# Will this change to a Trainium2 kernel pass its check?

The kernel runs 3 model parts in a row (siglip, confl, internlm) on the 8 cores of one Trainium2 chip. It is written with Tile and Bass and kept as a source tree under src/, which a build step joins into one file. The check builds it, runs it in the instruction-level simulator with the race detector on, and compares the outputs with a reference. The source before the change passes.

## The change

~~~diff
--- a/src/common/stream.py
+++ b/src/common/stream.py
@@ -1,25 +1,23 @@
-RINGS = {"sp": 16, "act": 12}
+RING = 16
 class Stream:
     def __init__(self, tc):
-        self.tc = tc
-        self.queue = {"sp": tc.nc.sync, "act": tc.nc.scalar}
-        self.ring = {q: [tc.alloc_semaphore(f"load_{q}{i}") for i in range(n)] for q, n in RINGS.items()}
-        self.turn = dict.fromkeys(RINGS, 0)
-    def load(self, tile, parts, queue="sp"):
-        sem = self.ring[queue][self.turn[queue] % RINGS[queue]]
-        self.turn[queue] += 1
+        self.tc, self.turn = tc, 0
+        self.ring = [tc.alloc_semaphore(f"load{i}") for i in range(RING)]
+    def load(self, tile, parts):
+        sem = self.ring[self.turn % RING]
+        self.turn += 1
         with self.tc.tile_critical(done={(sem, 16 * len(parts)): [tile[:]]}):
             for out, src in parts:
-                self.queue[queue].dma_start(out=out, in_=src).then_inc(sem, 16)
+                self.tc.nc.sync.dma_start(out=out, in_=src).then_inc(sem, 16)
     def whole(self, *items):
         for tile, src in items:
             self.load(tile, [(tile[:], src)])
-    def rows(self, rows, parts, queue="sp"):
+    def rows(self, rows, parts):
         at, items = 0, []
         for vec, n, w in parts:
             items.append((rows[at : at + n, 0:w], vec.rearrange("(a b) -> a b", b=w)))
             at += n
-        self.load(rows, items, queue)
+        self.load(rows, items)
     def after(self, tile):
         sync = self.tc.nc.sync
         sync.keepalive_nop([sync.lower_ap(tile[:])])
--- a/src/siglip/load.py
+++ b/src/siglip/load.py
@@ -5,14 +5,14 @@
 def first(e):
     s, i, x = e.sg, e.ins, e.ins["siglip_x"]
     e.stream.whole(*[(t, x[n * 128 : (n + 1) * 128, :]) for n, t in enumerate(s.xin)])
-    e.stream.load(s.ga16, [(s.ga16[:, n, :], i["siglip_" + v].rearrange("(p j) -> p j", j=K)) for n, v in enumerate(("g_a", "b_a"))], "act")
+    runs = "(p j) f -> p j f"
+    e.stream.load(s.wqkv, [(s.wqkv[:, :, j * 144 : (j + 1) * 144], i["siglip_w_" + n].rearrange(runs, j=K)) for j, n in enumerate("qkv")])
+    e.stream.load(s.ga16, [(s.ga16[:, n, :], i["siglip_" + v].rearrange("(p j) -> p j", j=K)) for n, v in enumerate(("g_a", "b_a"))])
+    e.nc.gpsimd.memset(s.rows[:], 0.0)
+    e.nc.vector.memset(s.qk[:], 0.0)
     full = [(i["siglip_" + n][:], 9, 128) for n in ("g_a", "b_a", "b_o", "g_m", "b_m", "b_down", "b_v")]
     up = i["siglip_b_up"]
-    e.nc.gpsimd.memset(s.rows[:], 0.0)
-    e.nc.vector.memset(s.qk[:], 0.0)
-    e.stream.rows(s.rows, [*full, (up[0:512], 4, 128), (up[512:538], 1, 26), (i["siglip_b_q"][:], 2, 72), (i["siglip_b_k"][:], 2, 72)], "act")
-    runs = "(p j) f -> p j f"
-    e.stream.load(s.wqkv, [(s.wqkv[:, :, j * 144 : (j + 1) * 144], i["siglip_w_" + n].rearrange(runs, j=K)) for j, n in enumerate("qkv")])
+    e.stream.rows(s.rows, [*full, (up[0:512], 4, 128), (up[512:538], 1, 26), (i["siglip_b_q"][:], 2, 72), (i["siglip_b_k"][:], 2, 72)])
 def vectors(e):
     s = e.sg
     e.nc.vector.tensor_copy(s.ga[:], s.ga16[:])
~~~

## Review

The diff folds two load rings (16 on sync, 12 on scalar) into one ring of 16 on sync and moves the wqkv load ahead of ga16 and rows. Which lines of src/ call the stream's load, whole, rows or after, and which of them still name a queue?

~~~text
$ grep -rnE 'stream\b|RINGS|"act"|Stream' src
src/main.py:4:from src.common.stream import Stream
src/main.py:23:        self.stream = Stream(tc)
src/schedule.py:22:    e.stream.after(e.sg.mixr)
src/schedule.py:29:    e.stream.after(e.sg.hall1)
src/schedule.py:44:    e.stream.after(e.cf.hall1)
src/schedule.py:54:    e.stream.after(e.cf.hall1)
src/schedule.py:64:    e.stream.after(e.cf.mixr)
src/schedule.py:76:    e.stream.after(e.cf.hall1)
src/schedule.py:81:    e.stream.after(e.cf.recv2)
src/internlm/cache.py:6:        e.stream.whole((e.il.KT[c], past[c * 1024 : c * 1024 + 1024, :].rearrange("(p j) e -> p j e", j=RUN)))
src/internlm/cache.py:28:    e.stream.whole(*[(e.il.V[c], past[:, c * 32 : c * 32 + 32, :]) for c in chunks])
src/internlm/load.py:2:from src.common.stream import blocks
src/internlm/load.py:4:    e.stream.rows(e.il.rows, [(e.ins["internlm_g_a"][:], 16, 128)])
src/internlm/load.py:9:    e.stream.whole(*[(t, e.ins["internlm_" + n][:, :].to_broadcast([128, 64])) for n, t in (("cos", s.cos), ("sin", s.sin))])
src/internlm/load.py:12:    e.stream.load(s.wqkv, [(s.wqkv[:, :, a : a + w], blocks(i["internlm_w_" + n])) for n, a, w in (("q", 0, 256), ("k", 256, 128), ("v", 384, 128))])
src/internlm/load.py:14:    e.stream.whole((e.il.wo, blocks(e.ins["internlm_w_o"])))
src/common/stream.py:1:RINGS = {"sp": 16, "act": 12}
src/common/stream.py:2:class Stream:
src/common/stream.py:5:        self.queue = {"sp": tc.nc.sync, "act": tc.nc.scalar}
src/common/stream.py:6:        self.ring = {q: [tc.alloc_semaphore(f"load_{q}{i}") for i in range(n)] for q, n in RINGS.items()}
src/common/stream.py:7:        self.turn = dict.fromkeys(RINGS, 0)
src/common/stream.py:9:        sem = self.ring[queue][self.turn[queue] % RINGS[queue]]
src/common/consts.py:38:    e.stream.whole((e.c.edge, nc.inline_tensor(table, name="edges")[bass.ds(pid, 1), :].to_broadcast([128, 2])))
src/confl/load.py:4:from src.common.stream import blocks
src/confl/load.py:9:    e.stream.rows(s.rows, [(i["confl_" + n][:], 8, 128) for n in VEC])
src/confl/load.py:11:    e.stream.rows(s.rows2, [(i["confl_" + n][:], r, 128) for n, r in VEC2])
src/confl/load.py:12:    e.stream.load(s.rows3, [(s.rows3[0:120, :], i["confl_taps"].rearrange("j (k p) -> (j k) p", p=128))])
src/confl/load.py:13:    e.stream.load(s.cst, [(s.cst[:, n, :, :], i["confl_" + c].rearrange("(t p) f -> p t f", p=128)) for n, c in enumerate(("cos", "sin"))])
src/confl/load.py:47:    e.stream.whole((s.f1up, blocks(i["confl_w_f1up"])), (s.f1down, blocks(i["confl_w_f1down"])))
src/confl/load.py:50:    e.stream.load(s.wqkv, [(s.wqkv[:, :, j * 128 : (j + 1) * 128], blocks(i["confl_w_" + n])) for j, n in enumerate("qkv")])
src/confl/load.py:52:    e.stream.whole((e.cf.wo, blocks(e.ins["confl_w_o"])))
src/confl/load.py:55:    e.stream.whole((w, blocks(e.ins["confl_w_pw1"])[:, 4 * half : 4 * half + 4, :]))
src/confl/load.py:57:    e.stream.whole((e.cf.pw2, blocks(e.ins["confl_w_pw2"])))
src/confl/load.py:60:    e.stream.whole((s.f2up, blocks(i["confl_w_f2up"])), (s.f2down, blocks(i["confl_w_f2down"])))
src/siglip/load.py:3:from src.common.stream import blocks
src/siglip/load.py:7:    e.stream.whole(*[(t, x[n * 128 : (n + 1) * 128, :]) for n, t in enumerate(s.xin)])
src/siglip/load.py:8:    e.stream.load(s.ga16, [(s.ga16[:, n, :], i["siglip_" + v].rearrange("(p j) -> p j", j=K)) for n, v in enumerate(("g_a", "b_a"))], "act")
src/siglip/load.py:13:    e.stream.rows(s.rows, [*full, (up[0:512], 4, 128), (up[512:538], 1, 26), (i["siglip_b_q"][:], 2, 72), (i["siglip_b_k"][:], 2, 72)], "act")
src/siglip/load.py:15:    e.stream.load(s.wqkv, [(s.wqkv[:, :, j * 144 : (j + 1) * 144], i["siglip_w_" + n].rearrange(runs, j=K)) for j, n in enumerate("qkv")])
src/siglip/load.py:24:    e.stream.whole((s.wo, blocks(i["siglip_w_o"])))
(42 lines in all)
~~~

Only siglip/load.py lines 8 and 13 pass the queue name "act" among the printed call lines, though two of the 42 lines are cut. From the after calls at schedule.py lines 22 and 29: in what order does the schedule issue loads, waits and compute around first and vectors?

~~~text
$ cat -n src/schedule.py | sed -n '1,60p'
1	from src.common import consts
2	from src.common.order import keep_warm
3	from src.confl import attn as cf_attn, conv, ffn as cf_ffn, load as cf_load, out as cf_out, proj as cf_proj, qkv as cf_qkv
4	from src.internlm import attn as il_attn, cache, load as il_load, out as il_out, qkv as il_qkv
5	from src.siglip import attn as sg_attn, ffn as sg_ffn, load as sg_load, norm_in, proj as sg_proj, qkv as sg_qkv
6	def siglip(e):
7	    sg_load.first(e)
8	    e.pid_dve, e.pid_pool = e.nc.vector.partition_id(), e.nc.gpsimd.partition_id()
9	    keep_warm(e, 5, 14)
10	    norm_in.norm_in(e)
11	    sg_load.vectors(e)
12	    sg_load.weights(e)
13	    cf_load.rows(e)
14	    il_load.rows(e)
15	    consts.edges(e)
16	    cf_load.weights_ffn1(e)
17	    sg_qkv.qkv(e)
18	    sg_attn.attention(e)
19	    sg_proj.residual_in(e)
20	    sg_ffn.prepare(e)
21	    keep_warm(e, 6, 18)
22	    e.stream.after(e.sg.mixr)
23	    cache.load_keys(e, range(0, 8))
24	    sg_proj.project(e)
25	    cf_load.vectors(e)
26	    il_load.vectors(e)
27	    cf_load.rotary(e)
28	    cf_ffn.prepare(e, "f1", e.cf.f1up, 6)
29	    e.stream.after(e.sg.hall1)
30	    cf_load.weights_qkv(e)
31	    cache.load_values(e, range(0, 2))
32	    cf_load.diagonals(e, range(0, 1))
33	    keep_warm(e, 7, 6)
34	    sg_ffn.up(e)
35	    cf_load.diagonals(e, range(1, 2))
36	    sg_ffn.down(e)
37	    cf_qkv.prepare(e)
38	    keep_warm(e, 6, 5)
39	    sg_ffn.total(e)
40	def confl(e):
41	    cf_ffn.norm_first(e)
42	    cf_load.diagonals(e, range(2, 5))
43	    keep_warm(e, 7, 22)
44	    e.stream.after(e.cf.hall1)
45	    cf_load.weights_out(e)
46	    il_load.angles(e)
47	    cf_ffn.first(e)
48	    cf_load.diagonals(e, range(5, 8))
49	    keep_warm(e, 6, 8)
50	    cf_ffn.total(e)
51	    cf_qkv.normed(e)
52	    cf_qkv.halo(e)
53	    keep_warm(e, 7, 12)
54	    e.stream.after(e.cf.hall1)
55	    cf_load.weights_pw1(e, 0)
56	    cf_load.weights_pw1(e, 1)
57	    cf_load.weights_pw2(e)
58	    cf_qkv.qkv(e)
59	    cf_attn.attention(e)
60	    cf_proj.window(e)
~~~

The call lines place both act loads in siglip/load.py, a file of the diff. Which instructions, in the whole file, write or read rows, ga16, qk and wqkv, and on which engines do they stand?

~~~text
$ cat -n src/siglip/load.py | sed -n '1,60p'
1	from concourse import bass, mybir
2	from src.common import consts
3	from src.common.stream import blocks
4	from src.siglip.config import K, SCALE
5	def first(e):
6	    s, i, x = e.sg, e.ins, e.ins["siglip_x"]
7	    e.stream.whole(*[(t, x[n * 128 : (n + 1) * 128, :]) for n, t in enumerate(s.xin)])
8	    e.stream.load(s.ga16, [(s.ga16[:, n, :], i["siglip_" + v].rearrange("(p j) -> p j", j=K)) for n, v in enumerate(("g_a", "b_a"))], "act")
9	    full = [(i["siglip_" + n][:], 9, 128) for n in ("g_a", "b_a", "b_o", "g_m", "b_m", "b_down", "b_v")]
10	    up = i["siglip_b_up"]
11	    e.nc.gpsimd.memset(s.rows[:], 0.0)
12	    e.nc.vector.memset(s.qk[:], 0.0)
13	    e.stream.rows(s.rows, [*full, (up[0:512], 4, 128), (up[512:538], 1, 26), (i["siglip_b_q"][:], 2, 72), (i["siglip_b_k"][:], 2, 72)], "act")
14	    runs = "(p j) f -> p j f"
15	    e.stream.load(s.wqkv, [(s.wqkv[:, :, j * 144 : (j + 1) * 144], i["siglip_w_" + n].rearrange(runs, j=K)) for j, n in enumerate("qkv")])
16	def vectors(e):
17	    s = e.sg
18	    e.nc.vector.tensor_copy(s.ga[:], s.ga16[:])
19	    consts.columns(e, 7, s.cols, s.rows, 72)
20	    e.nc.vector.tensor_scalar(s.cols[:, 68:70], s.cols[:, 68:70], SCALE, None, op0=mybir.AluOpType.mult)
21	def weights(e):
22	    s, i = e.sg, e.ins
23	    down = i["siglip_w_down"]
24	    e.stream.whole((s.wo, blocks(i["siglip_w_o"])))
25	    pid = e.nc.sync.partition_id()
26	    e.stream.whole((s.xo, i["siglip_x"][bass.ds(pid * 64, 64), :]), (s.wup, blocks(i["siglip_w_up"])))
27	    e.stream.load(s.wdown, [(s.wdown[:, 0:4, :], blocks(down[0:512, :])), (s.wdown[0:26, 4, :], down[512:538, :])])
~~~

siglip/load.py shows wqkv already on sync, line 15, and two memsets, which the diff puts behind the wqkv and ga16 loads and ahead of the rows load; schedule.py line 8 puts partition_id after first. How does the stream choose a semaphore for each load?

~~~text
$ cat -n src/common/stream.py | sed -n '1,40p'
1	RINGS = {"sp": 16, "act": 12}
2	class Stream:
3	    def __init__(self, tc):
4	        self.tc = tc
5	        self.queue = {"sp": tc.nc.sync, "act": tc.nc.scalar}
6	        self.ring = {q: [tc.alloc_semaphore(f"load_{q}{i}") for i in range(n)] for q, n in RINGS.items()}
7	        self.turn = dict.fromkeys(RINGS, 0)
8	    def load(self, tile, parts, queue="sp"):
9	        sem = self.ring[queue][self.turn[queue] % RINGS[queue]]
10	        self.turn[queue] += 1
11	        with self.tc.tile_critical(done={(sem, 16 * len(parts)): [tile[:]]}):
12	            for out, src in parts:
13	                self.queue[queue].dma_start(out=out, in_=src).then_inc(sem, 16)
14	    def whole(self, *items):
15	        for tile, src in items:
16	            self.load(tile, [(tile[:], src)])
17	    def rows(self, rows, parts, queue="sp"):
18	        at, items = 0, []
19	        for vec, n, w in parts:
20	            items.append((rows[at : at + n, 0:w], vec.rearrange("(a b) -> a b", b=w)))
21	            at += n
22	        self.load(rows, items, queue)
23	    def after(self, tile):
24	        sync = self.tc.nc.sync
25	        sync.keepalive_nop([sync.lower_ap(tile[:])])
26	def blocks(ap):
27	    return ap.rearrange("(k p) f -> p k f", p=128)
~~~

Siglip/load.py lines 8 to 15 use tiles s.rows, s.qk, s.ga16 and s.wqkv, and lines 7 to 27 give the load order without the number of xin tiles. Where in src/ are these tiles placed and used?

~~~text
$ grep -rnE 'ga16|\bxin\b|s\.qk\b|sg\.qk\b|s\.rows\b|sg\.rows|"qk"|"rows"|"wqkv"|s\.wqkv' src
src/internlm/plan.py:3:    "rows": (MID + 11520, [128, 128], BF),
src/internlm/plan.py:7:    "wqkv": (W_A + 32768, [128, 16, 512], BF),
src/internlm/load.py:12:    e.stream.load(s.wqkv, [(s.wqkv[:, :, a : a + w], blocks(i["internlm_w_" + n])) for n, a, w in (("q", 0, 256), ("k", 256, 128), ("v", 384, 128))])
src/internlm/qkv.py:7:    done = {(ac, 8): aps(s.wqkv, s.cols, s.tmp), (dv, 8): aps(s.wqkv, s.cols, s.tmp, *s.w)}
src/internlm/qkv.py:13:            nc.scalar.activation(tmp, s.wqkv[:, 8 + k, :], AF.Copy, scale=s.cols[:, 8 + k : 9 + k]).then_inc(ac, 1)
src/internlm/qkv.py:15:            nc.vector.scalar_tensor_tensor(s.w[k][:], s.wqkv[:, k, :], s.cols[:, k : k + 1], tmp, op0=OP.mult, op1=OP.add).then_inc(dv, 1)
src/common/attn.py:70:        (ss, 8): aps(*tensors["qk"]) + banks(e, 0, 1), (tt, 8): aps(P, e.c.ident_b) + banks(e, 2, 3), (mx, 8): aps(tensors["small"]) + banks(e, 0, 1),
src/confl/attn.py:29:        "qk": [s.q0, s.q1, s.k], "small": s.small, "send": [s.mixs],
src/confl/plan.py:4:    "rows": (MID + 8448, [128, 128], BF),
src/confl/plan.py:17:    "wqkv": (W_C, [128, K, 384], BF),
src/confl/load.py:9:    e.stream.rows(s.rows, [(i["confl_" + n][:], 8, 128) for n in VEC])
src/confl/load.py:16:    consts.columns(e, 7, s.cols, s.rows, 128)
src/confl/load.py:50:    e.stream.load(s.wqkv, [(s.wqkv[:, :, j * 128 : (j + 1) * 128], blocks(i["confl_w_" + n])) for j, n in enumerate("qkv")])
src/confl/qkv.py:18:    fold.fold(e, s.wqkv, K, spans, vec(s, "g_a"), s.b16[:, c : c + 8], 5, {"b16": s.b16, "cols": [s.cols, s.cols2]})
src/confl/qkv.py:30:        (pe, 5): aps(s.wqkv, s.hall0, s.hall1, e.c.rotT, s.qraw) + banks(e, 3, 4, 5, 6, 7), (pe, 6): aps(e.c.ones_b) + banks(e, 2), (ac, 3): aps(s.qraw, s.vT, s.cols2) + banks(e, 3, 4, 5),
src/confl/qkv.py:37:                    lhsT = s.wqkv[:, 4 * half + k, i * 128 : (i + 1) * 128]
src/siglip/norm_in.py:10:    xin, dve = s.xin, nc.vector
src/siglip/norm_in.py:20:            op = dve.bn_stats(bn(t)[:, 6 * j : 6 * j + 6], xin[t][:, j * 384 : (j + 1) * 384])
src/siglip/norm_in.py:42:        dve.tensor_scalar(s.xn[:, t, :], xin[t][:], col(t, 3), col(t, 2), op0=OP.mult, op1=OP.add).then_inc(dv, 1)
src/siglip/norm_in.py:44:        (dv, 18): aps(s.xn, *xin, s.small), (ac, 4): aps(s.xn, xin[2], xin[3], s.small), (po, 4): aps(e.c.mhalf, s.small),
src/siglip/norm_in.py:49:            nc.scalar.activation(s.xn[:, t, :], xin[t][:], AF.Copy, accum_out=sums(t, 0)).then_inc(ac, 1)
src/siglip/norm_in.py:52:            nc.scalar.activation(s.xn[:, t, :], xin[t][:], AF.Square, bias=col(t, 0), accum_out=sums(t, 1)).then_inc(ac, 1)
src/siglip/attn.py:16:                op = nc.tensor.matmul(ps, lhsT=s.wqkv[:, k, 3 * DH : 4 * DH], rhs=s.hT[:, k, :], start=k == 0, stop=k == K - 1)
src/siglip/attn.py:19:            nc.scalar.activation(s.qk[0:DH, 3, :], ps, AF.Identity, bias=s.cols[0:DH, 71:72]).then_inc(self.sem, 1)
src/siglip/attn.py:26:                        ps[:, j, :, :].rearrange("p h e -> p (h e)"), lhsT=s.hT[:, k, t * 128 : (t + 1) * 128], rhs=s.wqkv[:, k, 288:432], start=k == 0, stop=k == K - 1
src/siglip/attn.py:36:    q = [s.qk[:, h, :] for h in range(2)]
src/siglip/attn.py:37:    k = [s.qk[:, 2 + h, :] for h in range(2)]
src/siglip/attn.py:44:        "qk": [s.qk], "small": s.small, "send": [s.mixs],
src/siglip/attn.py:45:        "fill": {(fill.pe, 3): aps(s.wqkv, s.hT) + banks(e, 4, 5, 6), (fill.sem, 5): aps(s.qk, s.v, s.cols) + banks(e, 4, 5, 6)},
src/siglip/plan.py:4:    "rows": (MID + 8192, [128, 128], BF),
src/siglip/plan.py:7:    "wqkv": (W_A, [128, K, 432], BF),
src/siglip/plan.py:11:    **{f"xin{t}": (ACT + 2304 * t, [128, 1152], BF) for t in range(4)},
src/siglip/plan.py:14:    "qk": (ACT + 27648, [128, 4, 512], BF),
src/siglip/plan.py:23:    "ga16": (ACT + 51424, [128, 2, K], BF),
src/siglip/load.py:7:    e.stream.whole(*[(t, x[n * 128 : (n + 1) * 128, :]) for n, t in enumerate(s.xin)])
src/siglip/load.py:8:    e.stream.load(s.ga16, [(s.ga16[:, n, :], i["siglip_" + v].rearrange("(p j) -> p j", j=K)) for n, v in enumerate(("g_a", "b_a"))], "act")
src/siglip/load.py:11:    e.nc.gpsimd.memset(s.rows[:], 0.0)
src/siglip/load.py:12:    e.nc.vector.memset(s.qk[:], 0.0)
src/siglip/load.py:13:    e.stream.rows(s.rows, [*full, (up[0:512], 4, 128), (up[512:538], 1, 26), (i["siglip_b_q"][:], 2, 72), (i["siglip_b_k"][:], 2, 72)], "act")
src/siglip/load.py:15:    e.stream.load(s.wqkv, [(s.wqkv[:, :, j * 144 : (j + 1) * 144], i["siglip_w_" + n].rearrange(runs, j=K)) for j, n in enumerate("qkv")])
(48 lines in all)
~~~

The load method in the diff hands a count of 16 per part to tile_critical through done. Where in the library is tile_critical defined?

~~~text
$ grep -rnE 'tile_critical|done=|done:' lib/concourse
(library or docs, not printed)
~~~

stream.py lines 9 to 13 pick a ring slot by turn, and the library grep pointed to tile_rust.pyi line 849 for tile_critical with done at 854. What does that declaration say of which engine waits, of counts reused, and of writers of the same tile before it?

~~~text
$ cat -n lib/concourse/tile_rust.pyi | sed -n '845,924p'
(library or docs, not printed)
~~~

The tile grep gave siglip/plan.py lines 4, 7, 11, 14 and 23 for rows, wqkv, xin, qk and ga16. The hazards are reuse of a ring slot, shared bytes, wqkv loaded earlier, and sync order. What whole byte ranges do the siglip tiles take?

~~~text
$ cat -n src/siglip/plan.py | sed -n '1,50p'
1	from src.common.arena import ACT, BF, CONST, F32, MID, W_A, W_B
2	from src.siglip.config import K, W
3	PLAN = {
4	    "rows": (MID + 8192, [128, 128], BF),
5	    "cols": (CONST + 1824, [128, 72], F32),
6	    "b16": (CONST + 5920, [128, 9], BF),
7	    "wqkv": (W_A, [128, K, 432], BF),
8	    "wo": (W_A + 7776, [128, K, 1152], BF),
9	    "wup": (W_A + 28512, [128, K, 538], BF),
10	    "wdown": (W_A + 38208, [128, 5, 1152], BF),
11	    **{f"xin{t}": (ACT + 2304 * t, [128, 1152], BF) for t in range(4)},
12	    "xn": (ACT + 9216, [128, 4, 1152], BF),
13	    "hT": (ACT + 18432, [128, K, 512], BF),
14	    "qk": (ACT + 27648, [128, 4, 512], BF),
15	    "v": (ACT + 31744, [128, 4, 2, 73], BF),
16	    "P": (ACT + 32928, [128, 3, 512], BF),
17	    "PT": (ACT + 36000, [128, 2, 4, 512], BF),
18	    "small": (ACT + 44192, [128, 80], F32),
19	    "mixs": (ACT + 44512, [64, 8, 144], BF),
20	    "mixr": (ACT + 46816, [64, 8, 144], BF),
21	    "xo": (ACT + 49120, [64, 1152], BF),
22	    "mixT": (ACT, [128, K, W], BF),
23	    "ga16": (ACT + 51424, [128, 2, K], BF),
24	    "ga": (ACT + 51488, [128, 2, K], F32),
25	    "x1": (ACT + 1152, [128, K, W], F32),
26	    "xb": (ACT + 3456, [128, K, W], F32),
27	    "rall": (ACT + 5760, [128, 8, W], F32),
28	    "sq": (ACT + 8064, [128, K, W], BF),
29	    "hall0": (ACT + 9216, [128, 8, 4 * W], BF),
30	    "hall1": (ACT + 13312, [128, 8, 5 * W], BF),
31	    "h0": (ACT + 18432, [128, 4, W], BF),
32	    "h1": (ACT + 18944, [128, 5, W], BF),
33	    **{f"hid{m}": (ACT + 19584 + 1024 * m, [128, 512], BF) for m in range(5)},
34	    "xm": (ACT + 24704, [128, K, W], BF),
35	    **{f"send{i}": (ACT + 27648 + 3072 * i, [128, 8, 192], BF) for i in range(3)},
36	    **{f"recv{i}": (ACT + 36864 + 3072 * i, [128, 8, 192], BF) for i in range(3)},
37	    "yT": (ACT + 47264, [128, K, W], BF),
38	    "yn": (W_B, [128, 576], BF),
39	    "yall": (MID + 16384, [128, 8, 576], BF),
40	}
41	ARRIVALS = ("mixr", "hall0", "hall1", "rall", "recv0", "recv1", "recv2", "yall")
~~~

The Stream grep gave consts.py line 38, an edge load after il_load.rows on schedule.py line 15, and load.py line 19 calls consts.columns on rows. Which engines does columns use, and what stands around the edge load?

~~~text
$ cat -n src/common/consts.py | sed -n '1,60p'
1	import numpy as np
2	from concourse import bass, mybir
3	from src.common.arena import BF, F32, CONST
4	OP = mybir.AluOpType
5	PLAN = {
6	    "ident_b": (CONST + 0, [128, 128], BF),
7	    "ident_f": (CONST + 256, [128, 128], F32),
8	    "ones_f": (CONST + 768, [128, 128], F32),
9	    "ones_b": (CONST + 1280, [128, 128], BF),
10	    "edge": (CONST + 1536, [128, 2], F32),
11	    "rotT": (CONST + 1568, [128, 128], BF),
12	    "rs": (CONST + 2112, [128, 80], F32),
13	    "mhalf": (CONST + 5632, [128, 4], F32),
14	    "eps": (CONST + 6048, [128, 2], F32),
15	    "scrap": (CONST + 6080, [128, 2], F32),
16	}
17	def build(e):
18	    nc, c = e.nc, e.c
19	    nc.gpsimd.memset(c.mhalf[:], -0.5)
20	    nc.gpsimd.memset(c.ones_f[:], 1.0)
21	    nc.gpsimd.affine_select(
22	        c.ident_f[:], c.ones_f[:], pattern=[[-1, 128]], compare_op=OP.is_equal, fill=0.0, base=0, channel_multiplier=1
23	    )
24	    nc.gpsimd.tensor_copy(c.ident_b[:], c.ident_f[:])
25	    nc.gpsimd.memset(c.ones_b[:], 1.0)
26	    nc.gpsimd.memset(c.eps[:, 0:1], 1e-6)
27	    nc.gpsimd.memset(c.eps[:, 1:2], 1e-5)
28	    nc.gpsimd.memset(c.scrap[:], 1.0)
29	    for h in (0, 64):
30	        lo, hi = slice(h, h + 32), slice(h + 32, h + 64)
31	        nc.gpsimd.tensor_scalar(c.rotT[:, lo], c.ident_f[:, hi], -1.0, None, op0=OP.mult)
32	        nc.gpsimd.tensor_copy(c.rotT[:, hi], c.ident_f[:, lo])
33	def edges(e):
34	    nc = e.nc
35	    table = np.ones((8, 2), np.float32)
36	    table[0, 0] = table[7, 1] = 0.0
37	    pid = nc.sync.partition_id()
38	    e.stream.whole((e.c.edge, nc.inline_tensor(table, name="edges")[bass.ds(pid, 1), :].to_broadcast([128, 2])))
39	def columns(e, bank, cols, rows, n):
40	    nc, ps = e.nc, e.A.bf(bank, n)
41	    pe, dv = e.sem["pe"], e.sem["dv"]
42	    with e.tc.tile_critical(done={(pe, 1): [rows[:], e.c.ident_b[:], e.A.bank[bank][:]], (dv, 1): [cols[:], e.A.bank[bank][:]]}):
43	        nc.tensor.transpose(ps, rows[0:n, :], e.c.ident_b[0:n, 0:n]).then_inc(pe, 1)
44	        nc.vector.wait_ge(pe, 1)
45	        nc.vector.tensor_copy(cols[:, 0:n], ps).then_inc(dv, 1)
~~~

The library stub gave only the signature of tile_critical; plan.py puts ga16 at ACT+51424, clear of xo at ACT+49120, and columns waits on pe at 1. From done in stream.py line 11: which docs lines say how a handed-over semaphore is cleared and used again?

~~~text
$ grep -rnE 'done=|\bdone\b.*(semaphore|section|clear|count)|(reuse|re-use|again|cleared|clears).*(semaphore|section)|(semaphore|section).*(reuse|again|cleared|clears)' docs
(library or docs, not printed)
~~~

The docs grep gave, among others, lines of 02-tile.md between 118 and 172; by line 147 a value listed in done is relative to the semaphore's count where its section begins, and several sections may use one semaphore. What do those lines demand of the entry wait, of two sections on one semaphore and of a DMA that increments it?

~~~text
$ cat -n docs/trainium-docs/programming-models/02-tile.md | sed -n '116,176p'
(library or docs, not printed)
~~~

For sections with done and their listed semaphores, lines 147 to 157 of 02-tile.md give added entry counts, waits for earlier work on body tensors and increments held until the previous count completes. Tiles over MID+8192, hand-set orders and sync instructions are still open. Which lines of src/ place MID tiles, handshake, allocate semaphores or use sync directly?

~~~text
$ grep -rnE '\(MID|alloc_sbuf|alloc_semaphore|handshake|nc\.sync|manual|issue_after|barrier|scalar\.dma|Context\(' src
src/main.py:32:    with tc.manual_schedule():
src/internlm/plan.py:3:    "rows": (MID + 11520, [128, 128], BF),
src/internlm/plan.py:31:    "tmp": (MID + 25600, [128, 2, 512], F32),
src/internlm/out.py:26:    e.X.on_first(mybir.EngineType.SP, lambda: nc.sync.dma_start(out=e.outs[2][:, :], in_=s.yall[:].rearrange("p r f -> p (r f)")))
src/common/proj.py:71:            e.nc.sync.dma_start(out=out[:, c * F : (c + 1) * F].rearrange("(r p) f -> p r f", p=64), in_=every[64 * c : 64 * c + 64, :, :])
src/common/arena.py:21:        self.slab = nc.alloc_sbuf_tensor("slab", [128, TOTAL + 32], mybir.dt.uint8)
src/common/arena.py:27:        return self.nc.alloc_sbuf_tensor_at(name, list(shape), dtype, offset=BASE + offset)
src/common/stream.py:5:        self.queue = {"sp": tc.nc.sync, "act": tc.nc.scalar}
src/common/stream.py:6:        self.ring = {q: [tc.alloc_semaphore(f"load_{q}{i}") for i in range(n)] for q, n in RINGS.items()}
src/common/stream.py:24:        sync = self.tc.nc.sync
src/common/order.py:10:    return {n: tc.alloc_semaphore(n) for n in SEMS}
src/common/consts.py:37:    pid = nc.sync.partition_id()
src/confl/plan.py:4:    "rows": (MID + 8448, [128, 128], BF),
src/confl/plan.py:6:    "rows3": (MID + 8704, [128, 128], BF),
src/confl/plan.py:7:    "cst": (MID + 8960, [128, 2, 4, 32], BF),
src/confl/plan.py:8:    "rep": (MID + 9472, [128, 2, 4, 128], BF),
src/confl/plan.py:24:    **{f"diag{k}": (MID + 3840 * k, [128, 15, 128], BF) for k in range(8)},
src/confl/plan.py:69:    "zall": (MID, [128, 2, K * W], BF),
src/confl/plan.py:70:    "yall": (MID + 8192, [128, 8, 512], BF),
src/siglip/plan.py:4:    "rows": (MID + 8192, [128, 128], BF),
src/siglip/plan.py:39:    "yall": (MID + 16384, [128, 8, 576], BF),
src/siglip/load.py:25:    pid = e.nc.sync.partition_id()
~~~

The last grep showed manual_schedule at main.py line 32, one direct alloc_sbuf_tensor_at call in arena.py, and MID tiles over siglip's rows: confl yall at line 70 and diag2 at line 24. Other cores' writes into these bytes, and what stands ahead of the memset on GpSimd besides consts.build, were not read. Does the changed kernel pass the check?

## Verdict

1. The change folds two rings into 16 semaphores on nc.sync, issues wqkv before ga16 and rows, and puts both memsets after the wqkv and ga16 loads, ahead of the rows load. load.py lines 8 and 13 held the printed "act" arguments.
2. Overwrite: the rows memset still precedes the rows load in the trace. Both access one tile, so 02-tile.md line 153 makes the DMA wait. The qk memset shares no bytes with ga16, xin or wqkv (plan.py lines 7, 11, 14, 23).
3. Reads: load.py line 18 reads ga16, and consts.py line 43 transposes rows. Both tiles are listed in done, so readers wait for 2*16 = 32 and 11*16 = 176 above the entry count, all parts of the load.
4. Semaphores: two more loads shift later slots by two. Line 157 holds an increment until the previous count completes and counts from entry, so neither early wait nor early increment follows from reuse.
5. Queue order: with sync in traced order, rows waits for the GpSimd memset, and a reused slot waits for an older load on sync. Neither printed wait needs a later sync instruction. What precedes the memset on GpSimd beyond consts.build was not read, so that cycle stays open but unlikely.
6. Placement is unchanged. Confl's diag2 and yall overlap rows; by line 154 Tile orders accesses to tensors that alloc_sbuf_tensor_at put on shared bytes under different names, outside a section's body and at its edges, while other cores' writes stay open, likely much later.
7. The weightiest risk, blocked sync, likely costs time alone.

Forecast: passes.

## The check

~~~text
tile_stack_siglip_confl_internlm.py: 36 modules, 1634 lines
Relative error of output 0 in the simulator: 3.688e-03
Relative error of output 1 in the simulator: 5.435e-03
Relative error of output 2 in the simulator: 6.672e-03
1 passed
~~~

## What the pass rests on

The check printed 1 passed with three small relative errors; it does not show why. The done value in stream.py's load, 16 per part, is a candidate for what guards each load's readers. Where in the library are RaceCondition and SemaphoreRace raised or described?

~~~text
$ grep -rnE 'SemaphoreRace|RaceCondition' lib/concourse
(library or docs, not printed)
~~~

The changed load lists each tile at 16 times its number of parts, in the diff. Whether the detector treats a wait below that total as a semaphore race is not yet read. What do the docs say about waits that several DMA increments can meet?

~~~text
$ grep -rnE 'SemaphoreRace|RaceCondition|semaphore race|race detector' docs
(library or docs, not printed)
~~~

The first grep pointed to race_detector.pyi, SemaphoreRace at line 42 as a kind of RaceCondition, and line 141 on descriptors that do not prove completion; the docs grep gave no rule for a wait that several DMA increments meet. Which of the two does this stub tie to such a wait?

~~~text
$ cat -n lib/concourse/race_detector.pyi | sed -n '36,115p'
(library or docs, not printed)
~~~

Lines 41 and 42 of race_detector.pyi only derive SemaphoreRace from RaceCondition; they tie neither to a wait that several increments meet. The patch leaves the section's total listed and lets the tile count as finished at 16. Which failure, and from which load, does the check print?

The value 16 * len(parts) in Stream.load makes readers of a tile wait for every DMA of its section: three for wqkv, two for ga16, eleven for rows, now all on one ring. With the tile listed at 16 and the total listed without tiles, slot reuse keeps its order, but a reader passes after one part's worth of increments, which come from whichever DMAs land first. Stream.load puts no wait between the DMAs of a section, so the race detector should refuse such a wait with a semaphore race.

~~~diff
--- a/src/common/stream.py
+++ b/src/common/stream.py
@@ -6,7 +6,7 @@
     def load(self, tile, parts):
         sem = self.ring[self.turn % RING]
         self.turn += 1
-        with self.tc.tile_critical(done={(sem, 16 * len(parts)): [tile[:]]}):
+        with self.tc.tile_critical(done={(sem, 16 * len(parts)): [], (sem, 16): [tile[:]]}):
             for out, src in parts:
                 self.tc.nc.sync.dma_start(out=out, in_=src).then_inc(sem, 16)
     def whole(self, *items):
~~~

The build should accept the patch, and the run should end in a semaphore race: a SemaphoreRace on a load semaphore of a load with several parts, likely ga16, rows or wqkv, at a wait for 16.

~~~text
tile_stack_siglip_confl_internlm.py: 36 modules, 1634 lines
E   concourse.bass_interp.WorkerRaceCondition: Worker process crashed during simulation: 1 (exit code 1), 2 (exit code 1), 3 (exit code 1), 4 (exit code 1), 5 (exit code 1), 6 (exit code 1), 7 (exit code 1), 8 (exit code 1)
E   Worker 1 raised bass_rust.SemaphoreRace: DVE (I-474) waits for semaphore $120 load5 >= 16, which can be met by SP (I-328) (incremented it to 16) and also by SP (I-329) (incremented it to 32): on hardware the wait may pass after either.
E   (The other workers' errors are in this exception's `raised`, and on stderr.)
1 failed
~~~

## Why

In src/common/stream.py, load lists its tile in done at 16 times the number of parts, and each part's DMA adds 16 to the section's semaphore. The change kept that value when it moved ga16 and rows to nc.sync, and the changed kernel passed. With tiles listed at 16 and the total listed without tiles, the run raised SemaphoreRace: DVE waited for load5 >= 16, which either of two SP increments could meet. By the changed load order in src/siglip/load.py, after four xin tiles and wqkv, load5 is likely ga16. The runs do not isolate the memset order, the ring reuse or the move of wqkv. In these runs, loads of several parts held with their tiles listed at the full count, and listing them at one part's count failed on a wait that two increments could meet.

Read before the verdict: src/schedule.py:1-60, src/siglip/load.py:1-60, src/common/stream.py:1-40, lib/concourse/tile_rust.pyi:845-924, src/siglip/plan.py:1-50, src/common/consts.py:1-60, docs/trainium-docs/programming-models/02-tile.md:116-176.
